# Will this change to a Trainium2 kernel pass its check?

The kernel runs 3 model parts in a row (falcon, hunyuan, whisper) on the 8 cores of one Trainium2 chip. It is written with Tile and Bass and kept as a source tree under src/, which a build step joins into one file. The check builds it, runs it in the instruction-level simulator with the race detector on, and compares the outputs with a reference. The source before the change passes.

## The change

~~~diff
--- a/src/common/arena.py
+++ b/src/common/arena.py
@@ -18,19 +18,19 @@
     at: int
     banks: int = 1
     bufs: int = 1
-def pack(bufs, stages, limit=SBUF_BYTES, tries=2000):
+def pack(bufs, stages, limit=SBUF_BYTES, tries=3000):
     order = {s: i for i, s in enumerate(stages)}
     spans = {b.name: (order[b.first], order[b.last]) for b in bufs}
     sizes = {b.name: -(-b.size // ALIGN) * ALIGN * b.bufs for b in bufs}
+    dice = random.Random(0)
+    weight = {b: sizes[b] * (100 if spans[b] == (0, len(stages) - 1) else 1) for b in sizes}
     best = None
-    for n in range(tries):
-        dice = random.Random(n)
-        weight = {b.name: sizes[b.name] * (1 + (n > 0) * dice.random()) for b in bufs}
-        whole = {b.name: spans[b.name][1] - spans[b.name][0] >= len(stages) - 1 for b in bufs}
-        where = _place(sorted(sizes, key=lambda b: (not whole[b], -weight[b], b)), sizes, spans)
+    for _ in range(tries):
+        tried = {b: w * (1 + (best is not None) * (dice.random() - 0.5)) for b, w in weight.items()}
+        where = _place(sorted(sizes, key=lambda b: (-tried[b], b)), sizes, spans)
         peak = max(where[b] + sizes[b] for b in where)
-        if best is None or peak < best[0]:
-            best = peak, where
+        if best is None or peak <= best[0]:
+            best, weight = (peak, where), tried
         if peak <= limit:
             break
     assert best[0] <= limit, f"arena: needs {best[0]} bytes of {limit}"
--- a/src/common/stream.py
+++ b/src/common/stream.py
@@ -3,11 +3,12 @@
 from src.common.types import BF
 SLOT = 8192
 SLOTS = 8
-def bufs(first, last):
-    return [Buf(f"w.slot{i}", SLOT, first, last) for i in range(SLOTS)]
+MORE = 10
+def bufs(first, last, more_until):
+    return [Buf(f"w.slot{i}", SLOT, first, last if i < SLOTS else more_until) for i in range(MORE)]
 class Load:
-    def __init__(self, stream, number, shape, parts):
-        self.slot = number % SLOTS
+    def __init__(self, stream, slot, shape, parts):
+        self.slot = slot
         self.tile = stream.tiles[self.slot]
         count = 1
         for n in shape[1:]:
@@ -22,13 +23,13 @@
 class Stream:
     def __init__(self, env):
         self.env = env
-        self.tiles = [env.tile(f"w.slot{i}", [128, SLOT // 2], BF) for i in range(SLOTS)]
-        self.loaded = [env.tc.alloc_semaphore(f"loaded{i}") for i in range(SLOTS)]
-        self.planned, self.pending = 0, deque()
-    def plan(self, shape, *parts):
+        self.tiles = [env.tile(f"w.slot{i}", [128, SLOT // 2], BF) for i in range(MORE)]
+        self.loaded = [env.tc.alloc_semaphore(f"loaded{i}") for i in range(MORE)]
+        self.slot, self.pending = -1, deque()
+    def plan(self, shape, *parts, ring=SLOTS):
         parts = [p if isinstance(p, tuple) else (lambda view: view, p) for p in parts]
-        load = Load(self, self.planned, shape, parts)
-        self.planned += 1
+        self.slot = (self.slot + 1) % ring
+        load = Load(self, self.slot, shape, parts)
         self.pending.append(load)
         return load
     def issue(self, count):
--- a/src/falcon/mlp.py
+++ b/src/falcon/mlp.py
@@ -1,13 +1,14 @@
 from src.common.exchange import swap_with_pair
 from src.common.pipeline import contract, expand
+from src.common.stream import MORE, SLOTS
 from src.common.types import ACT, ALU, BF, F32
 from src.falcon import config as C
 PASSES = ((0, 1024, 4), (1024, 512, 8), (1536, 512, 8))
 def plan_loads(env):
     up, down, plan = env.ins["falcon_w_up"], env.ins["falcon_w_down"], env.stream.plan
-    env.kept["f.w_up"] = [plan([128, C.KT, 256], up[:, 256 * m : 256 * m + 256].rearrange("(k p) c -> p k c", p=128)) for m in range(C.FT // 2)]
+    env.kept["f.w_up"] = [plan([128, C.KT, 256], up[:, 256 * m : 256 * m + 256].rearrange("(k p) c -> p k c", p=128), ring=MORE) for m in range(C.FT // 2)]
     env.kept["f.w_down"] = [
-        [plan([128, k, width], down[128 * m : 128 * (m + k), at : at + width].rearrange("(k p) c -> p k c", p=128)) for m in range(0, C.FT, k)]
+        [plan([128, k, width], down[128 * m : 128 * (m + k), at : at + width].rearrange("(k p) c -> p k c", p=128), ring=SLOTS if at else MORE) for m in range(0, C.FT, k)]
         for at, width, k in PASSES
     ]
 def up(env, first, last):
--- a/src/falcon/out.py
+++ b/src/falcon/out.py
@@ -1,11 +1,12 @@
 from src.common.exchange import swap_with_pair
 from src.common.norms import RowStats, center_scale
+from src.common.stream import MORE
 from src.common.transpose import to_columns
 from src.common.types import ALU, BF, F32
 from src.falcon import config as C
 def plan_loads(env):
     w = env.ins["falcon_w_o"].rearrange("(r j p) c -> j p r c", j=2, p=128)
-    env.kept["f.w_o"] = [env.stream.plan([128, 2, C.D], w[j, :, 2 * s : 2 * s + 2, :]) for j in range(2) for s in range(4)]
+    env.kept["f.w_o"] = [env.stream.plan([128, 2, C.D], w[j, :, 2 * s : 2 * s + 2, :], ring=MORE) for j in range(2) for s in range(4)]
 def first_half(env):
     kept = env.kept
     kept["f.o"] = [env.bank(f"f.o{c}", [128, 512], F32) for c in range(4)]
--- a/src/falcon/plan.py
+++ b/src/falcon/plan.py
@@ -1,29 +1,29 @@
 from src.common.arena import Bank, Buf
 from src.falcon import config as C
-STAGES = ["f.norm", "f.qkv", "f.attn", "f.out", "f.norm2", "f.up", "f.down", "f.end"]
+STAGES = ["f.norm", "f.qkv", "f.attn0", "f.attn1", "f.out", "f.norm2", "f.up", "f.down", "f.end"]
 BUFS = [
     Buf("f.vrows", 256, "f.norm", "f.norm"),
     Buf("f.vcols", 512, "f.norm", "f.down"),
-    Buf("f.x", 4096, "f.norm", "f.norm", bufs=4),
-    Buf("f.xn", 4096, "f.norm", "f.norm", bufs=5),
-    *(Buf(f"f.w{n}", C.KT * C.COLS * 2, "f.norm", "f.qkv" if n == "v" else "f.attn") for n in "qkv"),
+    Buf("f.x", 4096, "f.norm", "f.norm", bufs=3),
+    Buf("f.xn", 4096, "f.norm", "f.norm", bufs=4),
+    *(Buf(f"f.w{n}", C.KT * C.COLS * 2, "f.norm", "f.qkv" if n == "v" else "f.attn0") for n in "qkv"),
     Buf("f.ln.stats", 96, "f.norm", "f.norm2", bufs=2),
     Buf("f.ln.mv", 32, "f.norm", "f.norm2", bufs=3),
-    Buf("f.hT", C.KT * C.T * 2, "f.norm", "f.attn"),
-    *(Buf(f"f.{n}{h}", C.T * 2, "f.norm", "f.attn") for n in "qk" for h in range(C.HEADS)),
+    Buf("f.hT", C.KT * C.T * 2, "f.norm", "f.attn0"),
+    *(Buf(f"f.{n}{h}", C.T * 2, "f.norm", "f.attn1") for n in "qk" for h in range(C.HEADS)),
     Buf("f.alibi", 2048, "f.norm", "f.norm"),
-    Buf("f.alibi_part", 3 * 2048, "f.norm", "f.norm"),
+    Buf("f.alibi_part", 3 * 1024, "f.norm", "f.norm"),
     Buf("f.slope", 32, "f.norm", "f.norm", bufs=2),
     Buf("f.iota", 2048, "f.norm", "f.norm"),
-    Buf("f.v", C.TT * C.HEADS * (C.HD + 1) * 2, "f.norm", "f.attn"),
-    *(Buf(f"f.mz{i}", 4 * (C.ROW_MAX + 1) * 2, "f.norm", "f.attn") for i in range(3)),
-    Buf("f.early", 32, "f.attn", "f.attn", bufs=2),
-    Buf("f.p", 8 * 1024, "f.attn", "f.attn", bufs=3),
-    Buf("f.rec", 32, "f.attn", "f.attn", bufs=2),
-    Buf("f.mix", C.TT * 128 * 2, "f.attn", "f.attn", bufs=2),
-    Buf("f.mixT", 2048, "f.attn", "f.out"),
+    Buf("f.v", C.TT * C.HEADS * (C.HD + 1) * 2, "f.norm", "f.attn1"),
+    *(Buf(f"f.mz{i}", 4 * (C.ROW_MAX + 1) * 2, "f.norm", "f.attn1") for i in range(3)),
+    Buf("f.early", 32, "f.attn0", "f.attn1", bufs=2),
+    Buf("f.p", 8 * 1024, "f.attn0", "f.attn1", bufs=3),
+    Buf("f.rec", 32, "f.attn0", "f.attn1", bufs=2),
+    Buf("f.mix", C.TT * 128 * 2, "f.attn0", "f.attn1", bufs=2),
+    Buf("f.mixT", 2048, "f.attn0", "f.out"),
     *(Buf(f"f.mixG{n}", 2048, "f.norm", "f.out") for n in range(2)),
-    Buf("f.xo", 4096, "f.attn", "f.out"),
+    Buf("f.xo", 4096, "f.attn0", "f.out"),
     Buf("f.x2", 8192, "f.out", "h.norm"),
     Buf("f.xn2", 4096, "f.norm2", "f.norm2"),
     Buf("f.h2T", 2 * 4096, "f.out", "f.up"),
--- a/src/falcon/prepare.py
+++ b/src/falcon/prepare.py
@@ -24,17 +24,6 @@
     nc.scalar.dma_start(out=slope[:], in_=env.ins["falcon_slope"].rearrange("(h a) -> h a", a=1))
     slope32 = env.tile("f.slope", [C.HEADS, 1], F32)
     nc.vector.tensor_copy(out=slope32[:], in_=slope[:])
-    part = env.tile("f.alibi_part", [C.HEADS, 3, C.T], BF)
-    for a in range(0, C.T, 512):
-        place = env.tile("f.iota", [C.HEADS, 512], I32)
-        nc.gpsimd.iota(out=place[:], pattern=[[1, 512]], base=a, channel_multiplier=0)
-        term = env.tile("f.alibi", [C.HEADS, 512], F32)
-        nc.gpsimd.tensor_copy(out=term[:], in_=place[:])
-        nc.gpsimd.tensor_scalar(out=term[:], in0=term[:], scalar1=slope32[:, 0:1], scalar2=None, op0=ALU.mult)
-        for i in range(3):
-            nc.gpsimd.tensor_copy(out=part[:, i, a : a + 512], in_=term[:])
-            if i < 2:
-                nc.gpsimd.tensor_tensor(out=term[:], in0=term[:], in1=part[:, i, a : a + 512], op=ALU.subtract)
     q, k = [], []
     for h in range(C.HEADS):
         q.append(env.tile(f"f.q{h}", [128, C.T], BF))
@@ -44,8 +33,19 @@
         nc.gpsimd.memset(q[h][C.ROW_MAX : C.ROW_MAX + 1, :], 0.0)
         nc.gpsimd.memset(k[h][64:128, :], 0.0)
         nc.gpsimd.memset(k[h][C.ROW_MAX : C.ROW_MAX + 1, :], 1.0)
+    for a in range(0, C.T, 512):
+        place = env.tile("f.iota", [C.HEADS, 512], I32)
+        nc.gpsimd.iota(out=place[:], pattern=[[1, 512]], base=a, channel_multiplier=0)
+        term = env.tile("f.alibi", [C.HEADS, 512], F32)
+        nc.gpsimd.tensor_copy(out=term[:], in_=place[:])
+        nc.gpsimd.tensor_scalar(out=term[:], in0=term[:], scalar1=slope32[:, 0:1], scalar2=None, op0=ALU.mult)
+        part = env.tile("f.alibi_part", [C.HEADS, 3, 512], BF)
         for i in range(3):
-            nc.scalar.dma_start(out=k[h][C.ROW_BIAS + i : C.ROW_BIAS + i + 1, :], in_=part[h : h + 1, i, :])
+            nc.gpsimd.tensor_copy(out=part[:, i, :], in_=term[:])
+            if i < 2:
+                nc.gpsimd.tensor_tensor(out=term[:], in0=term[:], in1=part[:, i, :], op=ALU.subtract)
+        for h in range(C.HEADS):
+            nc.scalar.dma_start(out=k[h][C.ROW_BIAS : C.AUG, a : a + 512], in_=part[h : h + 1, :, :])
     v = env.tile("f.v", [128, C.TT, C.HEADS, C.HD + 1], BF)
     nc.gpsimd.memset(v[:, :, :, C.HD : C.HD + 1], 1.0)
     env.kept |= {"f.q": q, "f.k": k, "f.v": v, "f.mz": MaxColumns(env, "f.mz", [128, 4, C.ROW_MAX + 1], 3)}
--- a/src/hunyuan/mem.py
+++ b/src/hunyuan/mem.py
@@ -1,11 +1,12 @@
 from src.common.exchange import all_gather
 from src.common.headnorm import head_rms
+from src.common.stream import MORE
 from src.common.transpose import leave, to_columns
 from src.common.types import BF, F32
 from src.hunyuan import config as C
 def plan_loads(env):
     split = lambda n: env.ins[f"hunyuan_w_{n}"].rearrange("(k p) c -> p k c", p=128)
-    env.kept["h.w_ckv"] = env.stream.plan([128, 2, C.MK, C.COLS], *((lambda view, i=i: view[:, i, :, :], split(n)) for i, n in enumerate(("ck", "cv"))))
+    env.kept["h.w_ckv"] = env.stream.plan([128, 2, C.MK, C.COLS], *((lambda view, i=i: view[:, i, :, :], split(n)) for i, n in enumerate(("ck", "cv"))), ring=MORE)
 def load(env):
     mem = env.kept["h.mem"] = env.tile("h.mem", [128, 2, C.MD], BF)
     env.stream.fill(mem[:], env.ins["hunyuan_mem"].rearrange("(t p) d -> p t d", p=128))
--- a/src/hunyuan/out.py
+++ b/src/hunyuan/out.py
@@ -73,12 +73,16 @@
     _transposed(env, kept["h.cmix"], mixT)
     x2 = kept["h.x2"] = env.tile("h.x2", [C.N, C.D], F32)
     stats = kept["h.stats"] = RowStats(env, "h.ln", C.N, len(C.CHUNKS))
-    for i, c in enumerate(C.CHUNKS):
-        ps = env.bank("h.cops", [C.N, c.stop - c.start], F32)
-        pairs = [env.rows.pair("h.co", C.N, c)]
-        pairs += [(mixT[:, k + j, :], kept["h.w_co"][k // 2][:, j, c]) for k, n in SLOTS for j in range(n)]
-        accumulate(env, ps[:], pairs)
-        nc.vector.tensor_tensor(out=x2[:, c], in0=ps[:], in1=kept["h.x1"][:, c], op=ALU.add)
+    ps = [env.bank(f"h.o{i}", [C.N, c.stop - c.start], F32) for i, c in enumerate(C.CHUNKS)]
+    groups = [(None, [env.rows.pair("h.co", C.N, c) for c in C.CHUNKS])]
+    groups += [(j == n - 1, [(mixT[:, k + j, :], kept["h.w_co"][k // 2][:, j, c]) for c in C.CHUNKS]) for k, n in SLOTS for j in range(n)]
+    for i, (slot_ends, group) in enumerate(groups):
+        for out, (lhsT, rhs) in zip(ps, group):
+            nc.tensor.matmul(out[:], lhsT=lhsT, rhs=rhs, start=i == 0, stop=i == len(groups) - 1)
+        if slot_ends:
+            env.stream.issue(1)
+    for i, (out, c) in enumerate(zip(ps, C.CHUNKS)):
+        nc.vector.tensor_tensor(out=x2[:, c], in0=out[:], in1=kept["h.x1"][:, c], op=ALU.add)
         stats.add(i, x2[:, c])
 def norm2(env):
     h2T = env.tile("h.h2T", [128, 2, C.KT, C.N], BF)
--- a/src/hunyuan/plan.py
+++ b/src/hunyuan/plan.py
@@ -6,7 +6,7 @@
     Buf("h.vcols", 256, "f.qkv", "h.up"),
     Buf("h.gain", 32, "f.qkv", "h.qkv"),
     Buf("h.silu", 64, "f.norm2", "f.norm2", bufs=3),
-    Buf("h.wmod", 2 * C.KT * C.MOD, "f.attn", "f.norm2"),
+    Buf("h.wmod", 2 * C.KT * C.MOD, "f.attn1", "f.norm2"),
     Buf("h.bmod", 2112, "f.norm2", "f.norm2"),
     Buf("h.modrow", 4224, "f.norm2", "f.up"),
     Buf("h.modrows", 512, "f.up", "f.down"),
@@ -76,7 +76,6 @@
     Bank("h.crow", 0, banks=2),
     Bank("h.cC", 2, banks=2, bufs=2),
     Bank("h.cpv", 0, bufs=2),
-    Bank("h.cops", 2, bufs=2),
     Bank("h.up", 0, bufs=4),
     Bank("h.dn", 0, banks=2, bufs=2),
 ]
--- a/src/schedule.py
+++ b/src/schedule.py
@@ -33,7 +33,7 @@
 STAGES = [*f_plan.STAGES, *h_plan.STAGES, *w_plan.STAGES]
 def buffers():
     first, last = STAGES[0], STAGES[-1]
-    shared = [*consts.bufs(first, last), *biasrows.bufs(first, last), *stream.bufs(first, last)]
+    shared = [*consts.bufs(first, last), *biasrows.bufs(first, last), *stream.bufs(first, last, "f.down")]
     return [*shared, *f_plan.BUFS, *h_plan.BUFS, *w_plan.BUFS]
 def arena(tc, stack):
     return Arena(tc, stack, buffers(), [*f_plan.BANKS, *h_plan.BANKS, *w_plan.BANKS], STAGES)
@@ -66,13 +66,13 @@
     f_prepare.rows(env)
     h_prepare.run(env)
     w_prepare.run(env)
-    env.stream.issue(8)
-    h_mod.load(env)
+    env.stream.issue(10)
     f_qkv.queries_keys(env, 0, 512, 512)
     f_qkv.values(env, range(4, 8))
     f_attn.pair(env, 0)
     f_qkv.queries_keys(env, 1, 0, 512)
     f_qkv.queries_keys(env, 1, 512, 512)
+    h_mod.load(env)
     f_attn.pair(env, 1)
     h_mem.load(env)
     w_mem.load(env)
@@ -139,11 +139,8 @@
         h_cross.run(env, filler)
         run_all(filler)
         h_out.cross_out(env)
-        env.stream.issue(3)
         run_all(w_mem.piece(env, 5))
         h_out.norm2(env)
-        with behind_loads(env, env.kept["h.h2T"][:, 1, :, :]):
-            env.stream.issue(3)
         w_attn.operands(env)
         h_mlp.up(env)
         w_attn.load_self(env)
~~~

## Review

The diff adds two stream slots, w.slot8 and w.slot9, and replaces the running index by a slot number in src/common/stream.py. Question: how do issue and the loaded semaphores guard the reuse of a slot in that file?

~~~text
$ cat -n src/common/stream.py | sed -n '1,80p'
1	from collections import deque
2	from src.common.arena import Buf
3	from src.common.types import BF
4	SLOT = 8192
5	SLOTS = 8
6	def bufs(first, last):
7	    return [Buf(f"w.slot{i}", SLOT, first, last) for i in range(SLOTS)]
8	class Load:
9	    def __init__(self, stream, number, shape, parts):
10	        self.slot = number % SLOTS
11	        self.tile = stream.tiles[self.slot]
12	        count = 1
13	        for n in shape[1:]:
14	            count *= n
15	        names = "abcd"[: len(shape) - 1]
16	        flat = self.tile[0 : shape[0], 0:count]
17	        self.view = flat.rearrange(f"p ({' '.join(names)}) -> p {' '.join(names)}", **dict(zip(names, shape[1:])))
18	        self.parts = parts
19	        self.section, self.count = None, 0
20	    def __getitem__(self, index):
21	        return self.view[index]
22	class Stream:
23	    def __init__(self, env):
24	        self.env = env
25	        self.tiles = [env.tile(f"w.slot{i}", [128, SLOT // 2], BF) for i in range(SLOTS)]
26	        self.loaded = [env.tc.alloc_semaphore(f"loaded{i}") for i in range(SLOTS)]
27	        self.planned, self.pending = 0, deque()
28	    def plan(self, shape, *parts):
29	        parts = [p if isinstance(p, tuple) else (lambda view: view, p) for p in parts]
30	        load = Load(self, self.planned, shape, parts)
31	        self.planned += 1
32	        self.pending.append(load)
33	        return load
34	    def issue(self, count):
35	        for _ in range(count):
36	            load = self.pending.popleft()
37	            for where, src in load.parts:
38	                self.fill(where(load.view), src)
39	    def fill(self, part, src):
40	        self.env.nc.sync.dma_start(out=part, in_=src)
~~~

The lines show that issue only starts DMAs on nc.sync into the slot tile; they show no wait, and no use of the loaded semaphores, of section or of count. The schedule hunks change the issues. Question: in which order do planning, issues and stages stand in src/schedule.py?

~~~text
$ cat -n src/schedule.py | sed -n '28,107p'
28	from src.whisper import mem as w_mem
29	from src.whisper import mlp as w_mlp
30	from src.whisper import out as w_out
31	from src.whisper import plan as w_plan
32	from src.whisper import prepare as w_prepare
33	STAGES = [*f_plan.STAGES, *h_plan.STAGES, *w_plan.STAGES]
34	def buffers():
35	    first, last = STAGES[0], STAGES[-1]
36	    shared = [*consts.bufs(first, last), *biasrows.bufs(first, last), *stream.bufs(first, last)]
37	    return [*shared, *f_plan.BUFS, *h_plan.BUFS, *w_plan.BUFS]
38	def arena(tc, stack):
39	    return Arena(tc, stack, buffers(), [*f_plan.BANKS, *h_plan.BANKS, *w_plan.BANKS], STAGES)
40	def _plan_loads(env):
41	    f_out.plan_loads(env)
42	    h_mem.plan_loads(env)
43	    f_mlp.plan_loads(env)
44	    h_qkv.plan_loads(env)
45	    h_out.plan_loads(env)
46	    h_mlp.plan_loads(env)
47	def run(env):
48	    consts.build(env)
49	    env.stream = Stream(env)
50	    env.rows = BiasRows(env)
51	    _plan_loads(env)
52	    f_norm.load(env, [0, 1])
53	    f_prepare.run(env)
54	    f_qkv.load(env, "q")
55	    f_norm.load(env, [2, 3])
56	    f_qkv.load(env, "k")
57	    f_qkv.load(env, "v")
58	    f_norm.run(env, [0, 1])
59	    f_norm.run(env, [2, 3])
60	    f_norm.load(env, [4, 5, 6, 7])
61	    f_prepare.score_operands(env)
62	    f_qkv.queries_keys(env, 0, 0, 256)
63	    f_qkv.queries_keys(env, 0, 256, 256)
64	    f_qkv.values(env, range(0, 4))
65	    f_norm.run(env, [4, 5, 6, 7])
66	    f_prepare.rows(env)
67	    h_prepare.run(env)
68	    w_prepare.run(env)
69	    env.stream.issue(8)
70	    h_mod.load(env)
71	    f_qkv.queries_keys(env, 0, 512, 512)
72	    f_qkv.values(env, range(4, 8))
73	    f_attn.pair(env, 0)
74	    f_qkv.queries_keys(env, 1, 0, 512)
75	    f_qkv.queries_keys(env, 1, 512, 512)
76	    f_attn.pair(env, 1)
77	    h_mem.load(env)
78	    w_mem.load(env)
79	    w_mem.begin(env)
80	    with pe_order(env):
81	        f_out.first_half(env)
82	        env.stream.issue(4)
83	        h_mem.turn(env)
84	        f_out.run(env)
85	        mod = h_mod.run(env)
86	        next(mod)
87	        weave(f_out.norm(env), mod)
88	        run_all(mod)
89	        with behind_loads(env, env.kept["f.h2T"][:, 1, :, :]):
90	            env.stream.issue(4)
91	        h_mod.share(env)
92	        mem = h_mem.run(env)
93	        next(mem)
94	        env.stream.issue(1)
95	        f_mlp.up(env, 0, 4)
96	        run_all(mem)
97	        f_mlp.up(env, 4, 32)
98	        h_mod.fetch(env)
99	        f_mlp.down(env, 0)
100	        for i in (0, 1, 2):
101	            w_mem.fetch(env, i)
102	        h_qkv.operands(env)
103	        h_norm.begin(env)
104	        f_mlp.finish(env, 0)
105	        h_norm.add(env, 0)
106	        h_norm.add(env, 1)
107	        f_mlp.down(env, 1)
~~~

The stream file left open who waits on loaded semaphores; the diff's last schedule hunk removes two groups of three issues and a behind_loads section near line 139. Question: what follows cross_out up to the end, and where do further issues stand?

~~~text
$ cat -n src/schedule.py | sed -n '108,185p'
108	        f_mlp.down(env, 2, 0, 24, refill=False)
109	        h_mod.columns(env)
110	        f_mlp.finish(env, 1)
111	        h_norm.add(env, 2)
112	        h_norm.run(env)
113	        f_mlp.down(env, 2, 24, 32, refill=False)
114	        f_mlp.finish(env, 2)
115	        for i in (0, 1):
116	            run_all(w_mem.piece(env, i))
117	            w_mem.fetch(env, i + 3)
118	        with behind_sends(env, env.kept["h.hG"]):
119	            f_finish.run(env)
120	        with behind_loads(env, env.kept["h.hG"]):
121	            env.stream.issue(4)
122	        h_qkv.run(env)
123	        env.stream.issue(2)
124	        with behind_loads(env, env.kept["h.q"][0]):
125	            f_finish.store(env)
126	        h_mod.gates(env)
127	        h_cross.operands(env)
128	        filler = w_mem.piece(env, 2, on_act=False)
129	        h_attn.run(env, filler)
130	        run_all(filler)
131	        w_mem.fetch(env, 5)
132	        h_out.run(env)
133	        filler = w_mem.piece(env, 3)
134	        run_all(filler)
135	        h_out.turn(env)
136	        h_out.cross_q(env)
137	        env.stream.issue(6)
138	        filler = w_mem.piece(env, 4, on_act=False)
139	        h_cross.run(env, filler)
140	        run_all(filler)
141	        h_out.cross_out(env)
142	        env.stream.issue(3)
143	        run_all(w_mem.piece(env, 5))
144	        h_out.norm2(env)
145	        with behind_loads(env, env.kept["h.h2T"][:, 1, :, :]):
146	            env.stream.issue(3)
147	        w_attn.operands(env)
148	        h_mlp.up(env)
149	        w_attn.load_self(env)
150	        w_out.load(env)
151	        w_attn.load_cross(env)
152	        w_mlp.load(env)
153	    with pe_order(env, DVE_):
154	        for i in range(3):
155	            h_mlp.down(env, i)
156	            w_layer.take(env, i)
157	        w_layer.begin(env)
158	    w_layer.run(env)
~~~

The stages show issues of 8, 4, 4 and 1, then f_mlp.up and f_mlp.down, with refill=False in pass 2. With two rings, a refill could write a slot still unread. Question: which loads do up and down of src/falcon/mlp.py read, and where do they ask for a refill?

~~~text
$ cat -n src/falcon/mlp.py | sed -n '1,70p'
1	from src.common.exchange import swap_with_pair
2	from src.common.pipeline import contract, expand
3	from src.common.types import ACT, ALU, BF, F32
4	from src.falcon import config as C
5	PASSES = ((0, 1024, 4), (1024, 512, 8), (1536, 512, 8))
6	def plan_loads(env):
7	    up, down, plan = env.ins["falcon_w_up"], env.ins["falcon_w_down"], env.stream.plan
8	    env.kept["f.w_up"] = [plan([128, C.KT, 256], up[:, 256 * m : 256 * m + 256].rearrange("(k p) c -> p k c", p=128)) for m in range(C.FT // 2)]
9	    env.kept["f.w_down"] = [
10	        [plan([128, k, width], down[128 * m : 128 * (m + k), at : at + width].rearrange("(k p) c -> p k c", p=128)) for m in range(0, C.FT, k)]
11	        for at, width, k in PASSES
12	    ]
13	def up(env, first, last):
14	    kept = env.kept
15	    h2T, cols = kept["f.h2T"], kept["f.cols"]
16	    if first == 0:
17	        kept["f.hid"] = env.tile("f.hid", [128, C.FT, 2, 128], BF)
18	    hid = kept["f.hid"]
19	    banks = [env.bank("f.up", [128, 2, 128], F32)[:] for _ in range(4)]
20	    expand(
21	        env, kept["f.w_up"], banks, range(first, last), 2,
22	        lhsT=lambda load, t, k: load[:, k, 128 * (t % 2) : 128 * (t % 2) + 128],
23	        rhs=[h2T[:, :, k, :] for k in range(C.KT)],
24	        out=lambda t: hid[:, t, :, :],
25	        func=ACT.Gelu_apprx_tanh,
26	        bias=lambda t: cols["b_up"][:, t : t + 1],
27	        refills=lambda t: t % 2,
28	    )
29	def down(env, n, first=0, last=C.FT, refill=True):
30	    nc, kept = env.nc, env.kept
31	    hid, x2 = kept["f.hid"], kept["f.x2"]
32	    at, width, k = PASSES[n]
33	    cuts = [slice(a, a + 512) for a in range(0, width, 512)]
34	    if first == 0:
35	        kept["f.dn"] = env.bank(f"f.dn{n}", [128, 2, width], F32)
36	    ps = kept["f.dn"]
37	    begin = [(ps[:, 1, c], *env.rows.pair("f.down", 128, slice(at + c.start, at + c.stop))) for c in cuts] if first == 0 else []
38	    def sums(load, t):
39	        return [(ps[:, who, c], hid[:, t, 1 - who, :], load[:, t % k, c], who == 1) for who in range(2) for c in cuts]
40	    def empty(s, step):
41	        part = kept["f.part"] = env.tile(f"f.part{n}", [128, width], BF)
42	        s.wait(nc.scalar, "pe", step)
43	        s.step("act", nc.scalar.copy(out=part[:], in_=ps[:, 0, :]), part, ps)
44	        side = x2[:, at : at + width]
45	        s.wait(nc.vector, "pe", step)
46	        s.step("dve", nc.vector.tensor_tensor(out=side, in0=ps[:, 1, :], in1=side, op=ALU.add), side, ps)
47	    contract(env, kept["f.w_down"][n], k, range(first, last), C.FT - 1, begin, sums, lambda t: int(refill and t % k == k - 1), empty if last == C.FT else None)
48	    if last == C.FT:
49	        got = kept[f"f.got{n}"] = env.tile(f"f.got{n}", [128, width], BF)
50	        swap_with_pair(env, got[:], kept["f.part"][:])
51	def finish(env, n):
52	    kept = env.kept
53	    at, width, _ = PASSES[n]
54	    side = slice(at, at + width)
55	    if n == 0:
56	        kept["f.y0"] = env.tile("f.y0", [128, C.D], BF)
57	    env.nc.vector.tensor_tensor(out=kept["f.y0"][:, side], in0=kept["f.x2"][:, side], in1=kept[f"f.got{n}"][:], op=ALU.add)
~~~

The diff's src/falcon/mlp.py hunk shows expand and contract imported from src/common/pipeline.py. Question: does that file issue a new load after each slot's last read, and which semaphore waits does it set around the slots?

~~~text
$ cat -n src/common/pipeline.py | sed -n '1,80p'
1	from src.common.types import ACT
2	class Section:
3	    def __init__(self, env):
4	        self.env = env
5	        if "sems" not in env.kept:
6	            env.kept["sems"] = {e: env.tc.alloc_semaphore(f"{e}_steps") for e in ("pe", "act", "dve")}
7	        self.sems = env.kept["sems"]
8	        self.steps = dict.fromkeys(self.sems, 0)
9	        self.loads = {}
10	        self.used = {}
11	        self.done, self.last = {}, {}
12	    def __enter__(self):
13	        self.critical = self.env.tc.tile_critical(done=self.done)
14	        self.critical.__enter__()
15	        return self
16	    def __exit__(self, *error):
17	        if error[0] is None:
18	            for tile, at in self.last.values():
19	                for sem, count in at.items():
20	                    self.done.setdefault((sem, count), []).append(tile)
21	        return self.critical.__exit__(*error)
22	    def touch(self, sem, count, *views):
23	        for view in views:
24	            tile = view.tensor.ap()
25	            self.last.setdefault(view.tensor.name, (tile, {}))[1][sem] = count
26	    def step(self, engine, instruction, *views):
27	        instruction.then_inc(self.sems[engine], 1)
28	        self.steps[engine] += 1
29	        self.touch(self.sems[engine], self.steps[engine], *views)
30	        return self.steps[engine]
31	    def wait(self, engine, other, step):
32	        if step > 0:
33	            engine.wait_ge(self.sems[other], step)
34	    def ready(self, load):
35	        if load.section is self:
36	            self.env.nc.tensor.wait_ge(self.env.stream.loaded[load.slot], load.count)
37	    def used_up(self, load, step):
38	        self.used[load.slot] = step
39	    def refill(self, count=1):
40	        stream, sync = self.env.stream, self.env.nc.sync
41	        for _ in range(count):
42	            if not stream.pending:
43	                return
44	            load = stream.pending.popleft()
45	            self.wait(sync, "pe", self.used.get(load.slot, 0))
46	            for where, src in load.parts:
47	                sync.dma_start(out=where(load.view), in_=src).then_inc(stream.loaded[load.slot], 16)
48	                self.loads[load.slot] = self.loads.get(load.slot, 0) + 16
49	            load.section, load.count = self, self.loads[load.slot]
50	            self.touch(stream.loaded[load.slot], load.count, load.view)
51	def expand(env, loads, banks, tiles, per_load, lhsT, rhs, out, func, bias, refills):
52	    nc = env.nc
53	    with Section(env) as s:
54	        for t in tiles:
55	            load = loads[t // per_load]
56	            if t % per_load == 0:
57	                s.ready(load)
58	            n = t - tiles[0]
59	            ps = banks[n % len(banks)]
60	            s.wait(nc.tensor, "act", n - len(banks) + 1)
61	            pairs = [(lhsT(load, t, k), r) for k, r in enumerate(rhs)]
62	            for k, (a, b) in enumerate(pairs):
63	                mm = nc.tensor.matmul(ps, lhsT=a, rhs=b, start=k == 0, stop=k == len(pairs) - 1)
64	            at = s.step("pe", mm, load.view, *rhs)
65	            s.used_up(load, at)
66	            s.wait(nc.scalar, "pe", at)
67	            s.step("act", nc.scalar.activation(out=out(t), in_=ps, func=func, bias=bias(t)), ps, out(t), bias(t))
68	            s.refill(refills(t))
69	def contract(env, loads, per_load, tiles, last_tile, begin, sums, refills, finish=None):
70	    nc = env.nc
71	    with Section(env) as s:
72	        for out, a, b in begin:
73	            nc.tensor.matmul(out, lhsT=a, rhs=b, start=True, stop=False)
74	            s.touch(s.sems["pe"], 1, out, a, b)
75	        for n, t in enumerate(tiles):
76	            load = loads[t // per_load]
77	            if n == 0 or t % per_load == 0:
78	                s.ready(load)
79	            views = [load.view]
80	            for out, a, b, started in sums(load, t):
~~~

Lines 31 to 50 of src/common/pipeline.py show that a refill waits for the used-up step of its own target slot in the same section, and skips the wait if that entry is missing. The ring change from 10 to 8 opens such a hazard. Question: how does contract order its last reads, used_up and refills?

~~~text
$ cat -n src/common/pipeline.py | sed -n '69,125p'
69	def contract(env, loads, per_load, tiles, last_tile, begin, sums, refills, finish=None):
70	    nc = env.nc
71	    with Section(env) as s:
72	        for out, a, b in begin:
73	            nc.tensor.matmul(out, lhsT=a, rhs=b, start=True, stop=False)
74	            s.touch(s.sems["pe"], 1, out, a, b)
75	        for n, t in enumerate(tiles):
76	            load = loads[t // per_load]
77	            if n == 0 or t % per_load == 0:
78	                s.ready(load)
79	            views = [load.view]
80	            for out, a, b, started in sums(load, t):
81	                mm = nc.tensor.matmul(out, lhsT=a, rhs=b, start=t == 0 and not started, stop=t == last_tile)
82	                views += [out, a]
83	            at = s.step("pe", mm, *views)
84	            s.used_up(load, at)
85	            s.refill(refills(t))
86	        if finish:
87	            finish(s, at)
~~~

The count of loads at the ring change also depends on C.FT, and on anything else that takes from the pending queue. Question: where over src/ are FT set, refills or issue called, and loads planned?

~~~text
$ grep -rnE '\bFT\b *=|refill|stream\.issue|\bplan\(|stream\.plan|pending|SLOTS|\bSection\(|env\.stream\b' src
src/hunyuan/config.py:11:FT = FF_CORE // 128
src/hunyuan/mem.py:8:    env.kept["h.w_ckv"] = env.stream.plan([128, 2, C.MK, C.COLS], *((lambda view, i=i: view[:, i, :, :], split(n)) for i, n in enumerate(("ck", "cv"))))
src/hunyuan/mem.py:11:    env.stream.fill(mem[:], env.ins["hunyuan_mem"].rearrange("(t p) d -> p t d", p=128))
src/hunyuan/mlp.py:6:    up, down, plan = env.ins["hunyuan_w_up"], env.ins["hunyuan_w_down"], env.stream.plan
src/hunyuan/mlp.py:7:    env.kept["h.w_up"] = [plan([128, C.KT, 256], up[:, 256 * m : 256 * m + 256].rearrange("(k p) c -> p k c", p=128)) for m in range(C.FT // 2)]
src/hunyuan/mlp.py:9:        [plan([128, 8, c.stop - c.start], down[1024 * m : 1024 * m + 1024, c].rearrange("(k p) c -> p k c", p=128)) for m in range(C.FT // 8)]
src/hunyuan/mlp.py:24:        refills=lambda t: t % 2,
src/hunyuan/mod.py:8:    env.stream.fill(w[:], env.ins["hunyuan_w_mod"].rearrange("(k p) c -> p k c", p=128))
src/hunyuan/mod.py:18:    env.stream.fill(bias[:], env.ins["hunyuan_b_mod"].rearrange("(a d) -> a d", a=1))
src/hunyuan/mod.py:35:        env.stream.fill(rows[C.KT * i : C.KT * i + C.KT, :], flat[C.D * j : C.D * j + C.D].rearrange("(k p) -> k p", p=128))
src/hunyuan/mod.py:42:        env.stream.fill(gate[:], src.to_broadcast([C.N, C.D]))
src/hunyuan/qkv.py:9:    plan = env.stream.plan
src/hunyuan/qkv.py:10:    env.kept["h.w_qk"] = plan([128, 2, C.KT, C.COLS], *((lambda view, i=i: view[:, i, :, :], split(n)) for i, n in enumerate("qk")))
src/hunyuan/qkv.py:11:    env.kept["h.w_v"] = plan([128, C.KT, C.COLS], split("v"))
src/hunyuan/out.py:11:SLOTS = [(k, min(2, C.KT - k)) for k in range(0, C.KT, 2)]
src/hunyuan/out.py:13:    kept, plan, w = env.kept, env.stream.plan, env.ins["hunyuan_w_o"]
src/hunyuan/out.py:23:        kept["h.w_o"].append(plan([128, C.MINE, C.D], *parts))
src/hunyuan/out.py:26:        kept[f"h.w_{name}"] = [plan([128, n, C.D], w[128 * k : 128 * (k + n), :].rearrange("(j p) c -> p j c", p=128)) for k, n in SLOTS]
src/hunyuan/out.py:45:            env.stream.issue(1)
src/hunyuan/out.py:61:        pairs += [(x1T[:, k + j, :], kept["h.w_cq"][k // 2][:, j, side]) for k, n in SLOTS for j in range(n)]
src/hunyuan/out.py:79:        pairs += [(mixT[:, k + j, :], kept["h.w_co"][k // 2][:, j, c]) for k, n in SLOTS for j in range(n)]
src/whisper/config.py:10:FT = FF_CORE // 128
src/whisper/mem.py:11:        env.stream.fill(t[:, i, :, :], env.ins[f"whisper_w_{n}"].rearrange("(k p) c -> p k c", p=128)[:, :, bass.ds(at, C.COLS)])
src/whisper/mem.py:26:    env.stream.fill(mem[:], env.ins["whisper_mem"][ITEM * i : ITEM * i + ITEM, :].rearrange("(t p) d -> p t d", p=128))
src/whisper/mlp.py:8:    env.stream.fill(up[:], env.ins["whisper_w_up"].rearrange("(k p) c -> p k c", p=128))
src/whisper/mlp.py:10:    env.stream.fill(down[:], env.ins["whisper_w_down"].rearrange("(k p) c -> p k c", p=128))
src/whisper/out.py:11:        env.stream.fill(w[:, i, :, :], env.ins[f"whisper_w_{n}"].rearrange("(k p) c -> p k c", p=128))
src/schedule.py:49:    env.stream = Stream(env)
src/schedule.py:69:    env.stream.issue(8)
src/schedule.py:82:        env.stream.issue(4)
src/schedule.py:90:            env.stream.issue(4)
src/schedule.py:94:        env.stream.issue(1)
src/schedule.py:108:        f_mlp.down(env, 2, 0, 24, refill=False)
src/schedule.py:113:        f_mlp.down(env, 2, 24, 32, refill=False)
src/schedule.py:121:            env.stream.issue(4)
src/schedule.py:123:        env.stream.issue(2)
src/schedule.py:137:        env.stream.issue(6)
src/schedule.py:142:        env.stream.issue(3)
src/schedule.py:146:            env.stream.issue(3)
src/common/stream.py:5:SLOTS = 8
(70 lines in all)
~~~

Contract refills right after a step (lines 83 to 85), in down after a load's last step (src/falcon/mlp.py line 47), waiting on the target slot's entry. The grep's first forty lines gave FT for hunyuan and whisper, not falcon, and show no second guard for a slot. Question: what is falcon's FT, which decides the slot counts?

~~~text
$ grep -rnE '^(FT|FF|FF_CORE|KT|D|T|TT|HEADS|HD|AUG|ROW|COLS|CHUNKS|N|MOD|MINE|[A-Z_, ]+) *=' src
src/hunyuan/norm.py:6:CUTS = ((0, 512), (512, 1024), (1024, C.D))
src/hunyuan/cross.py:5:GROUPS = 4
src/hunyuan/config.py:1:T = 768
src/hunyuan/config.py:2:N = 96
src/hunyuan/config.py:3:D = 1408
src/hunyuan/config.py:4:KT = D // 128
src/hunyuan/config.py:5:HEADS = 16
src/hunyuan/config.py:6:MINE = 2
src/hunyuan/config.py:7:HD = 88
src/hunyuan/config.py:8:COLS = MINE * HD
src/hunyuan/config.py:9:FF = 6144
src/hunyuan/config.py:10:FF_CORE = FF // 2
src/hunyuan/config.py:11:FT = FF_CORE // 128
src/hunyuan/config.py:12:MEM, MD = 256, 1024
src/hunyuan/config.py:13:MK = MD // 128
src/hunyuan/config.py:14:MOD = 6 * D // 8
src/hunyuan/config.py:15:EPS = 1e-6
src/hunyuan/config.py:16:SCALE = 0.106600358
src/hunyuan/config.py:17:ROW_MAX = 96
src/hunyuan/config.py:18:AUG = 97
src/hunyuan/config.py:19:QT = T // 128
src/hunyuan/config.py:20:CHUNKS = (slice(0, 512), slice(512, 1024), slice(1024, D))
src/hunyuan/config.py:21:ALL = ("core_a", "core_b", "hbm")
src/hunyuan/config.py:22:SHARDS = {
src/hunyuan/attn.py:8:CUTS = ((0, 512), (512, C.T))
src/hunyuan/attn.py:9:Q = C.T // 2
src/hunyuan/attn.py:10:QT = Q // 128
src/hunyuan/attn.py:11:UNITS = [(h, half) for h in range(C.MINE) for half in range(2)]
src/hunyuan/plan.py:3:STAGES = ["h.norm", "h.qkv", "h.attn", "h.out", "h.cq", "h.cross", "h.co", "h.norm2", "h.up", "h.down", "h.end"]
src/hunyuan/plan.py:4:BUFS = [
src/hunyuan/plan.py:57:BANKS = [
src/hunyuan/mod.py:5:PART = C.MOD // 3
src/hunyuan/qkv.py:12:SENT = 96
src/hunyuan/out.py:10:QUAD = 4 * C.HD
src/hunyuan/out.py:11:SLOTS = [(k, min(2, C.KT - k)) for k in range(0, C.KT, 2)]
src/whisper/config.py:1:N = 96
src/whisper/config.py:2:D = 1280
src/whisper/config.py:3:KT = D // 128
src/whisper/config.py:4:MINE = 3
src/whisper/config.py:5:HD = 64
(110 lines in all)
~~~

The hunks change the arena's search and end w.slot8 and w.slot9 at f.down, so bytes may pass to later tiles. Question: how does src/common/arena.py place buffers and banks?

~~~text
$ cat -n src/common/arena.py | sed -n '1,80p'
1	import math
2	import random
3	from dataclasses import dataclass
4	import concourse.bass as bass
5	ALIGN = 32
6	BANK = 2048
7	SBUF_BYTES = 212_800
8	@dataclass(frozen=True)
9	class Buf:
10	    name: str
11	    size: int
12	    first: str
13	    last: str
14	    bufs: int = 1
15	@dataclass(frozen=True)
16	class Bank:
17	    name: str
18	    at: int
19	    banks: int = 1
20	    bufs: int = 1
21	def pack(bufs, stages, limit=SBUF_BYTES, tries=2000):
22	    order = {s: i for i, s in enumerate(stages)}
23	    spans = {b.name: (order[b.first], order[b.last]) for b in bufs}
24	    sizes = {b.name: -(-b.size // ALIGN) * ALIGN * b.bufs for b in bufs}
25	    best = None
26	    for n in range(tries):
27	        dice = random.Random(n)
28	        weight = {b.name: sizes[b.name] * (1 + (n > 0) * dice.random()) for b in bufs}
29	        whole = {b.name: spans[b.name][1] - spans[b.name][0] >= len(stages) - 1 for b in bufs}
30	        where = _place(sorted(sizes, key=lambda b: (not whole[b], -weight[b], b)), sizes, spans)
31	        peak = max(where[b] + sizes[b] for b in where)
32	        if best is None or peak < best[0]:
33	            best = peak, where
34	        if peak <= limit:
35	            break
36	    assert best[0] <= limit, f"arena: needs {best[0]} bytes of {limit}"
37	    return best[1]
38	def _place(names, sizes, spans):
39	    placed, where = [], {}
40	    for name in names:
41	        (lo, hi), size, at = spans[name], sizes[name], 0
42	        for start, end, first, last in sorted(placed):
43	            if first <= hi and lo <= last and start < at + size and at < end:
44	                at = end
45	        placed.append((at, at + size, lo, hi))
46	        where[name] = at
47	    return where
48	class Arena:
49	    def __init__(self, tc, stack, bufs, banks, stages):
50	        self.bufs = {b.name: b for b in bufs}
51	        self.banks = {b.name: b for b in banks}
52	        assert len(self.bufs) == len(bufs) and len(self.banks) == len(banks), "arena: a name is used twice"
53	        self.where = pack(bufs, stages)
54	        self.sbuf = stack.enter_context(tc.tile_pool(name="arena", bufs=1))
55	        self.psum = stack.enter_context(tc.tile_pool(name="banks", bufs=1, space=bass.MemoryType.PSUM))
56	    def tile(self, name, shape, dtype):
57	        b = self.bufs[name]
58	        size = -(-b.size // ALIGN) * ALIGN
59	        return _view(self.sbuf, name, shape, dtype, size, b.bufs, self.where[name])
60	    def bank(self, name, shape, dtype):
61	        b = self.banks[name]
62	        return _view(self.psum, name, shape, dtype, b.banks * BANK, b.bufs, b.at * BANK)
63	def _view(pool, name, shape, dtype, size, bufs, offset):
64	    count = math.prod(shape[1:])
65	    assert count * dtype_size(dtype) <= size, f"arena: {name} {shape} does not fit {size} bytes"
66	    label = name.replace(".", "_")
67	    flat = pool.tile([128, size // dtype_size(dtype)], dtype, name=label, tag=label, bufs=bufs, offset=offset)
68	    names = "abcd"[: len(shape) - 1]
69	    spread = f"p ({' '.join(names)}) -> p {' '.join(names)}"
70	    return flat[0 : shape[0], 0:count].rearrange(spread, **dict(zip(names, shape[1:])))
71	def dtype_size(dtype):
72	    return 2 if "bfloat16" in str(dtype) else 4
~~~

The diff replaces the bank h.cops by banks h.o0 and on in cross_out and issues one load after each slot. Question: which readers and issues in src/hunyuan/out.py surround those banks and slots?

~~~text
$ cat -n src/hunyuan/out.py | sed -n '8,84p'
8	from src.hunyuan import config as C
9	from src.hunyuan.norm import shifted
10	QUAD = 4 * C.HD
11	SLOTS = [(k, min(2, C.KT - k)) for k in range(0, C.KT, 2)]
12	def plan_loads(env):
13	    kept, plan, w = env.kept, env.stream.plan, env.ins["hunyuan_w_o"]
14	    kept["h.w_o"] = []
15	    for r in range(8):
16	        parts = []
17	        for h in range(C.MINE):
18	            first = C.HD * (C.MINE * r + h)
19	            rows = min(128, C.D - first)
20	            parts.append((lambda view, h=h, rows=rows: view[0:rows, h, :], w[first : first + rows, :]))
21	            if rows < 128:
22	                parts.append((lambda view, h=h, rows=rows: view[rows:128, h, :], w[0 : 128 - rows, :]))
23	        kept["h.w_o"].append(plan([128, C.MINE, C.D], *parts))
24	    for name in ("cq", "co"):
25	        w = env.ins[f"hunyuan_w_{name}"]
26	        kept[f"h.w_{name}"] = [plan([128, n, C.D], w[128 * k : 128 * (k + n), :].rearrange("(j p) c -> p j c", p=128)) for k, n in SLOTS]
27	def _transposed(env, x, out, blocks=range(C.KT)):
28	    for k in blocks:
29	        ps = env.bank("h.tr", [128, C.N], BF)
30	        env.nc.tensor.transpose(out=ps[:], in_=x[:, 128 * k : 128 * k + 128], identity=env.consts.ident[: C.N, : C.N])
31	        leave(env, out[:, k, :], ps[:], on_act=k % 2)
32	def run(env):
33	    nc, kept = env.nc, env.kept
34	    mixG, w = kept["h.mixG"], kept["h.w_o"]
35	    x1 = kept["h.x1"] = env.tile("h.x1", [C.N, C.D], F32)
36	    x1b = kept["h.x1b"] = env.tile("h.x1b", [C.N, C.D], BF)
37	    x1T = kept["h.x1T"] = env.tile("h.x1T", [128, C.KT, C.N], BF)
38	    ps = [env.bank(f"h.o{i}", [C.N, c.stop - c.start], F32) for i, c in enumerate(C.CHUNKS)]
39	    groups = [[env.rows.pair("h.o", C.N, c) for c in C.CHUNKS]]
40	    groups += [[(mixG[:, r, h, :], w[r][:, h, c]) for c in C.CHUNKS] for r in range(8) for h in range(C.MINE)]
41	    for i, group in enumerate(groups):
42	        for out, (lhsT, rhs) in zip(ps, group):
43	            nc.tensor.matmul(out[:], lhsT=lhsT, rhs=rhs, start=i == 0, stop=i == len(groups) - 1)
44	        if i and i % C.MINE == 0:
45	            env.stream.issue(1)
46	    for out, c in zip(ps, C.CHUNKS):
47	        nc.vector.tensor_tensor(out=x1[:, c], in0=out[:], in1=kept["h.m2"][:, c], op=ALU.mult)
48	        nc.vector.tensor_tensor(out=x1[:, c], in0=x1[:, c], in1=kept["f.y0"][0 : C.N, c], op=ALU.add)
49	        nc.scalar.copy(out=x1b[:, c], in_=x1[:, c])
50	def turn(env):
51	    for c in C.CHUNKS:
52	        _transposed(env, env.kept["h.x1b"], env.kept["h.x1T"], range(c.start // 128, c.stop // 128))
53	def cross_q(env):
54	    nc, kept = env.nc, env.kept
55	    x1T = kept["h.x1T"]
56	    cq = kept["h.cq"]
57	    def project(g):
58	        side = slice(QUAD * g, QUAD * g + QUAD)
59	        ps = env.bank("h.cqps", [C.N, 4, C.HD], F32)
60	        pairs = [env.rows.pair("h.cq", C.N, side)]
61	        pairs += [(x1T[:, k + j, :], kept["h.w_cq"][k // 2][:, j, side]) for k, n in SLOTS for j in range(n)]
62	        accumulate(env, ps[:].rearrange("p h d -> p (h d)"), pairs)
63	        return head_rms(env, "h.rms2", ps[:], C.EPS)
64	    def turn(q, g):
65	        pt = env.bank("h.cqT", [C.HD, 4, C.N], BF)
66	        for h in range(4):
67	            nc.tensor.transpose(out=pt[:, h, :], in_=q[:, h, :], identity=env.consts.ident[: C.N, : C.N])
68	        leave(env, cq[0 : C.HD, 4 * g : 4 * g + 4, :], pt[:], on_act=True)
69	    one_behind((lambda g=g: project(g), lambda q, g=g: turn(q, g)) for g in range(4))
70	def cross_out(env):
71	    nc, kept = env.nc, env.kept
72	    mixT = env.tile("h.cmixT", [128, C.KT, C.N], BF)
73	    _transposed(env, kept["h.cmix"], mixT)
74	    x2 = kept["h.x2"] = env.tile("h.x2", [C.N, C.D], F32)
75	    stats = kept["h.stats"] = RowStats(env, "h.ln", C.N, len(C.CHUNKS))
76	    for i, c in enumerate(C.CHUNKS):
77	        ps = env.bank("h.cops", [C.N, c.stop - c.start], F32)
78	        pairs = [env.rows.pair("h.co", C.N, c)]
79	        pairs += [(mixT[:, k + j, :], kept["h.w_co"][k // 2][:, j, c]) for k, n in SLOTS for j in range(n)]
80	        accumulate(env, ps[:], pairs)
81	        nc.vector.tensor_tensor(out=x2[:, c], in0=ps[:], in1=kept["h.x1"][:, c], op=ALU.add)
82	        stats.add(i, x2[:, c])
83	def norm2(env):
84	    h2T = env.tile("h.h2T", [128, 2, C.KT, C.N], BF)
~~~

Falcon's FT was not in the forty lines, but schedule lines 108 and 113 end pass 2 at tile 32. Arena fixes offsets; run in src/hunyuan/out.py issues one load after every second weight group, inside its loop over seventeen groups. In down pass 0, load 3 in slot 8 would refill slot 0, held by load 5. Question: how is tile_critical's inside ordered?

~~~text
$ grep -rnE 'tile_critical|[Rr]ace.?detect|race condition|detect_race' docs
(library or docs, not printed)
~~~

The w_o hunk keeps slots 0 to 7, and schedule line 82 issues four loads after first_half. Question: does src/falcon/out.py read w_o loads 0 to 3 in first_half, ahead of the issue that now writes slots 0 to 3, and the rest in run?

~~~text
$ cat -n src/falcon/out.py | sed -n '7,45p'
7	    w = env.ins["falcon_w_o"].rearrange("(r j p) c -> j p r c", j=2, p=128)
8	    env.kept["f.w_o"] = [env.stream.plan([128, 2, C.D], w[j, :, 2 * s : 2 * s + 2, :]) for j in range(2) for s in range(4)]
9	def first_half(env):
10	    kept = env.kept
11	    kept["f.o"] = [env.bank(f"f.o{c}", [128, 512], F32) for c in range(4)]
12	    groups = [[env.rows.pair("f.o", 128, _side(c)) for c in range(4)]]
13	    groups += zip(*(_heads(env, 0, c) for c in range(4)))
14	    for i, group in enumerate(groups):
15	        for ps, (lhsT, rhs) in zip(kept["f.o"], group):
16	            env.nc.tensor.matmul(ps[:], lhsT=lhsT, rhs=rhs, start=i == 0, stop=False)
17	def run(env):
18	    nc, kept = env.nc, env.kept
19	    xo = kept["f.xo"]
20	    x2 = kept["f.x2"] = env.tile("f.x2", [128, C.D], F32)
21	    stats = kept["f.stats"] = RowStats(env, "f.ln", 128, 4)
22	    for c, ps in enumerate(kept["f.o"]):
23	        for i, (lhsT, rhs) in enumerate(_heads(env, 1, c)):
24	            nc.tensor.matmul(ps[:], lhsT=lhsT, rhs=rhs, start=False, stop=i == 7)
25	        nc.vector.tensor_tensor(out=x2[:, _side(c)], in0=ps[:], in1=xo[:, _side(c)], op=ALU.add)
26	        stats.add(c, x2[:, _side(c)])
27	def _side(c):
28	    return slice(512 * c, 512 * c + 512)
29	def _heads(env, j, c):
30	    return [(env.kept[f"f.mixG{j}"][:, r, :], env.kept["f.w_o"][4 * j + r // 2][:, r % 2, _side(c)]) for r in range(8)]
31	def norm(env):
32	    kept = env.kept
33	    x2, cols = kept["f.x2"], kept["f.cols"]
34	    mv = kept["f.stats"].finish(C.EPS)
35	    xn = env.tile("f.xn2", [128, C.D], BF)
36	    h2T = env.tile("f.h2T", [128, 2, C.KT, 128], BF)
37	    for c in range(4):
38	        side = slice(512 * c, 512 * c + 512)
39	        center_scale(env, xn[:, side], x2[:, side], mv, 128)
40	        for k in range(4 * c, 4 * c + 4):
41	            to_columns(env, "f.tr2", h2T[:, 0, k, :], [xn[:, 128 * k : 128 * k + 128]], cols["g_m"][:, k : k + 1], cols["b_m"][:, k : k + 1], on_act=k % 2)
42	        yield
43	    swap_with_pair(env, h2T[:, 1, :, :], h2T[:, 0, :, :])
44	    kept["f.h2T"] = h2T
~~~

src/falcon/out.py reads w_o loads 0 to 3 in first_half and 4 to 7 in run, so those issues follow their readers. The grep pointed to lines 118 to 128 of the Tile page, which say that Tile puts no waits of its own between the instructions of a critical section's body. Still open: whether the arena fits, the users of banks h.o0 to h.o2, and later tiles on the bytes of slots 8 and 9. Question: does the check report the unguarded refill?

## Verdict

1. The change runs ten slots for w_o, ckv, f.w_up and down pass 0, then eight. Before, load i+8 used load i's slot.
2. Plan order: w_o 0-7 (slots 0-7), ckv 8 (8), up 9-24 (9, 0-9, 0-4), pass 0 25-32 (5-9, 0-2), pass 1 33-36 (3-6), pass 2 37-40 (7, 0-2).
3. Issues before up: 10+4+4+1 = 19, loads 0-18. Up refills after each of 16 loads, giving 19-34. Contract refills after each pass 0 load (mlp.py line 47), still one for one, in slots 8 and 9 as well.
4. After load 28 (slot 8) comes load 38 into slot 0, held by load 30, unread. Section.refill (pipeline.py line 45) waits on used.get(0, 0), which is 0, so it sets no wait on pe_steps. Load 30 belongs to the earlier section, so ready (line 35) waits for nothing. Between the instructions of one tile_critical body Tile puts no waits of its own. DMA write and matmul reads are unordered: the race detector likely fires. Load 39 does the same to load 31 in slot 1.
5. The surplus of two persists: pass 1 and the issue of four before h_qkv.run also reach unread slots.
6. Closed: w_o reads precede issues (out.py lines 9-30). Open: arena peak (pack asserts), banks h.o0 to h.o2, bytes after slots 8 and 9, the moved h_mod.load, the alibi DMA. The refill weighs most: likely a data race, with wrong values behind it.

Forecast: data race.

## The check

~~~text
tile_stack_falcon_hunyuan_whisper.py: 46 modules, 2097 lines
E   concourse.bass_interp.WorkerRaceCondition: Worker process crashed during simulation: 1 (exit code 1), 2 (exit code 1), 3 (exit code 1), 4 (exit code 1), 5 (exit code 1), 6 (exit code 1), 7 (exit code 1), 8 (exit code 1)
E   Worker 1 raised bass_rust.RaceCondition: Single-core race (core 0)
E   WRITE(w_slot0_120) without proper synchronization with prior op READ(w_slot0_120) which is PE instruction #2449, but this WRITE is only synchronized with PE instructions through #2414. The current op is SDMA packets on HWDGE queue of SP (qSPDynamicHW) engines 0,1,2,3,4,5,6,7,8,9,10,11,12,13,14,15 (#97 on engine 0).
E   Prior Instruction I-2933 :  PE Matmult out=[dt.float32@f_dn0_2838_set+1024:[[2048, 128], [1, 512]]] in=[dt.bfloat16@w_slot0_120_set:[[4096, 128], [1, 512]], dt.bfloat16@f_hid_2132_set+5120:[[8192, 128], [1, 128]]] start_tensor_calc=False stop_tensor_calc=False tile_size=(128, 128) tile_position=(0, 0)  layer=timed_kernel
E   Current Instruction I-2913 :  SP DMACopy wait:S[loaded0]>=32 out=[dt.bfloat16@w_slot0_120_set:[[4096, 128], [512, 8], [1, 512]]] in=[dt.bfloat16@falcon_w_down_set+2098688:[[2048, 128], [262144, 8], [1, 512]]] queue=qSPDynamicHW mode=Copy oob_is_err=True cce_op=AluOpType.bypass single_packet=False ant_dge_precooked=True  update:S[loaded0]+=16 layer=timed_kernel
E   Prior READ AP: PhysicalAccessPattern(ap=[[4096, 128], [1, 512]], offset=0, dtype=dt.bfloat16, dynamic_ap_info=None, memref='w_slot0_120', memsetref='w_slot0_120_set', shape_register=None, bass_ap=None)
E   Current WRITE AP: PhysicalAccessPattern(ap=[[4096, 128], [512, 8], [1, 512]], offset=0, dtype=dt.bfloat16, dynamic_ap_info=None, memref='w_slot0_120', memsetref='w_slot0_120_set', shape_register=None, bass_ap=None)
E   Shadow view of prior READ:953
E   Shadow view of current WRITE:1637
E   Prior Instruction Traceback:
E     File "test_sim_stack_falcon_hunyuan_whisper.py", line 1161, in test_tile_stack_falcon_hunyuan_whisper
E       _rtest()
E     File "test_sim_stack_falcon_hunyuan_whisper.py", line 867, in test_tile_stack_falcon_hunyuan_whisper
E       _ret = tile_stack_falcon_hunyuan_whisper_kernel(tc, ins, outs)
E     File "src/main.py:12, in tile_stack_falcon_hunyuan_whisper_kernel
E       schedule__run(env)
E     File "src/schedule.py:99, in schedule__run
E       falcon_mlp__down(env, 0)
E     File "src/falcon/mlp.py:48, in falcon_mlp__down
E       common_pipeline__contract(env, kept["f.w_down"][n], k, range(first, last), falcon_config__FT - 1, begin, sums, lambda t: int(refill and t % k == k - 1), empty if last == falcon_config__FT else None)
E     File "src/common/pipeline.py:81, in common_pipeline__contract
E       mm = nc.tensor.matmul(out, lhsT=a, rhs=b, start=t == 0 and not started, stop=t == last_tile)
E   Current Instruction Traceback:
E     File "test_sim_stack_falcon_hunyuan_whisper.py", line 1161, in test_tile_stack_falcon_hunyuan_whisper
E       _rtest()
E     File "test_sim_stack_falcon_hunyuan_whisper.py", line 867, in test_tile_stack_falcon_hunyuan_whisper
E       _ret = tile_stack_falcon_hunyuan_whisper_kernel(tc, ins, outs)
E     File "src/main.py:12, in tile_stack_falcon_hunyuan_whisper_kernel
E       schedule__run(env)
E     File "src/schedule.py:99, in schedule__run
E       falcon_mlp__down(env, 0)
E     File "src/falcon/mlp.py:48, in falcon_mlp__down
E       common_pipeline__contract(env, kept["f.w_down"][n], k, range(first, last), falcon_config__FT - 1, begin, sums, lambda t: int(refill and t % k == k - 1), empty if last == falcon_config__FT else None)
E     File "src/common/pipeline.py:85, in common_pipeline__contract
E       s.refill(refills(t))
E     File "src/common/pipeline.py:47, in refill
E       sync.dma_start(out=where(load.view), in_=src).then_inc(stream.loaded[load.slot], 16)
E   caused by RuntimeError: in instruction I-2913: OpDebugInfo(OpDebugInfoData { op_name: None, tensorizer_id: None, filename: Some("tile_stack_falcon_hunyuan_whisper.py"), lineno: Some(547), bass_funcname: Some("common_pipeline__Section.refill"), kernel_name: Some("test_tile_stack_falcon_hunyuan_whisper:timed_kernel"), 
E   (The other workers' errors are in this exception's `raised`, and on stderr.)
1 failed
~~~

## Finding the cause

The check reports the race in down pass 0: the DMA of pipeline.py line 47 writes w_slot0 without being ordered after a read by the matmul of line 81. A cure could skip the refill for loads whose slot is outside the eight. Question: where do the changed files use SLOTS, MORE and slot numbers, and is SLOTS already imported in src/falcon/mlp.py?

~~~text
$ grep -rnE 'SLOTS|MORE|\.slot\b|refill and' src
src/hunyuan/mem.py:3:from src.common.stream import MORE
src/hunyuan/mem.py:9:    env.kept["h.w_ckv"] = env.stream.plan([128, 2, C.MK, C.COLS], *((lambda view, i=i: view[:, i, :, :], split(n)) for i, n in enumerate(("ck", "cv"))), ring=MORE)
src/hunyuan/out.py:11:SLOTS = [(k, min(2, C.KT - k)) for k in range(0, C.KT, 2)]
src/hunyuan/out.py:26:        kept[f"h.w_{name}"] = [plan([128, n, C.D], w[128 * k : 128 * (k + n), :].rearrange("(j p) c -> p j c", p=128)) for k, n in SLOTS]
src/hunyuan/out.py:61:        pairs += [(x1T[:, k + j, :], kept["h.w_cq"][k // 2][:, j, side]) for k, n in SLOTS for j in range(n)]
src/hunyuan/out.py:78:    groups += [(j == n - 1, [(mixT[:, k + j, :], kept["h.w_co"][k // 2][:, j, c]) for c in C.CHUNKS]) for k, n in SLOTS for j in range(n)]
src/common/stream.py:5:SLOTS = 8
src/common/stream.py:6:MORE = 10
src/common/stream.py:8:    return [Buf(f"w.slot{i}", SLOT, first, last if i < SLOTS else more_until) for i in range(MORE)]
src/common/stream.py:11:        self.slot = slot
src/common/stream.py:12:        self.tile = stream.tiles[self.slot]
src/common/stream.py:26:        self.tiles = [env.tile(f"w.slot{i}", [128, SLOT // 2], BF) for i in range(MORE)]
src/common/stream.py:27:        self.loaded = [env.tc.alloc_semaphore(f"loaded{i}") for i in range(MORE)]
src/common/stream.py:28:        self.slot, self.pending = -1, deque()
src/common/stream.py:29:    def plan(self, shape, *parts, ring=SLOTS):
src/common/stream.py:31:        self.slot = (self.slot + 1) % ring
src/common/stream.py:32:        load = Load(self, self.slot, shape, parts)
src/common/pipeline.py:36:            self.env.nc.tensor.wait_ge(self.env.stream.loaded[load.slot], load.count)
src/common/pipeline.py:38:        self.used[load.slot] = step
src/common/pipeline.py:45:            self.wait(sync, "pe", self.used.get(load.slot, 0))
src/common/pipeline.py:47:                sync.dma_start(out=where(load.view), in_=src).then_inc(stream.loaded[load.slot], 16)
src/common/pipeline.py:48:                self.loads[load.slot] = self.loads.get(load.slot, 0) + 16
src/common/pipeline.py:49:            load.section, load.count = self, self.loads[load.slot]
src/common/pipeline.py:50:            self.touch(stream.loaded[load.slot], load.count, load.view)
src/falcon/mlp.py:3:from src.common.stream import MORE, SLOTS
src/falcon/mlp.py:9:    env.kept["f.w_up"] = [plan([128, C.KT, 256], up[:, 256 * m : 256 * m + 256].rearrange("(k p) c -> p k c", p=128), ring=MORE) for m in range(C.FT // 2)]
src/falcon/mlp.py:11:        [plan([128, k, width], down[128 * m : 128 * (m + k), at : at + width].rearrange("(k p) c -> p k c", p=128), ring=SLOTS if at else MORE) for m in range(0, C.FT, k)]
src/falcon/mlp.py:48:    contract(env, kept["f.w_down"][n], k, range(first, last), C.FT - 1, begin, sums, lambda t: int(refill and t % k == k - 1), empty if last == C.FT else None)
src/falcon/out.py:3:from src.common.stream import MORE
src/falcon/out.py:9:    env.kept["f.w_o"] = [env.stream.plan([128, 2, C.D], w[j, :, 2 * s : 2 * s + 2, :], ring=MORE) for j in range(2) for s in range(4)]
~~~

Yes: src/falcon/mlp.py line 3 imports SLOTS, each Load carries its slot, and line 48 refills after every load of pass 0, including those in slots 8 and 9, which the ring of eight no longer uses. Question: does the kernel pass if those two loads ask for no refill?

The message names a DMA write of w_slot0 from pipeline.py line 47, not ordered after the matmul read of line 81; both come from f_mlp.down(env, 0). With ring=MORE in plan_loads, pass 0 occupies slots 5 to 9 and 0 to 2; pass 1 takes 3 to 6 and pass 2 takes 7, 0, 1, 2. Line 48 of mlp.py still asks for one refill per load. After the load in slot 8, the pending head is the second load of pass 2, in slot 0, where pass 0's sixth load is unread. Section.refill waits for used.get(0, 0), so it sets no wait on pe_steps. The drop from ten to eight slots needs two refills fewer; the change to ring=SLOTS if at else MORE set this off.

~~~diff
--- a/src/falcon/mlp.py
+++ b/src/falcon/mlp.py
@@ -45,7 +45,8 @@
         side = x2[:, at : at + width]
         s.wait(nc.vector, "pe", step)
         s.step("dve", nc.vector.tensor_tensor(out=side, in0=ps[:, 1, :], in1=side, op=ALU.add), side, ps)
-    contract(env, kept["f.w_down"][n], k, range(first, last), C.FT - 1, begin, sums, lambda t: int(refill and t % k == k - 1), empty if last == C.FT else None)
+    loads = kept["f.w_down"][n]
+    contract(env, loads, k, range(first, last), C.FT - 1, begin, sums, lambda t: int(refill and t % k == k - 1 and loads[t // k].slot < SLOTS), empty if last == C.FT else None)
     if last == C.FT:
         got = kept[f"f.got{n}"] = env.tile(f"f.got{n}", [128, width], BF)
         swap_with_pair(env, got[:], kept["f.part"][:])
~~~

Likely passes. Pass 0 then refills six times and pass 1 four times, each into the slot just used up, so the later issues again meet emptied slots. The arena, the banks of cross_out and the bytes after slots 8 and 9 were not all worked through, so another fault there remains possible.

~~~text
tile_stack_falcon_hunyuan_whisper.py: 46 modules, 2098 lines
Relative error of output 0 in the simulator: 4.730e-03
Relative error of output 1 in the simulator: 5.083e-03
Relative error of output 2 in the simulator: 6.662e-03
1 passed
~~~

## Why

In src/falcon/mlp.py the change plans down pass 0 on the ring of ten slots and the later passes on eight, but line 48 still asked for one refill per load. After the pass 0 load in slot 8, the next pending load belonged to w.slot0, where the sixth load of pass 0 was still to be read. Section.refill in src/common/pipeline.py found no used-up step for slot 0 and set no wait on pe_steps. The check raised RaceCondition on w_slot0, in down pass 0. With the refills after slots 8 and 9 left out, the check passed.

In the source before the change and in the version that passed, each refill in the down passes went into the slot just used up; in the version that failed, at least one went into a slot still to be read.

Read before the verdict: src/common/stream.py:1-80, src/schedule.py:28-107, src/schedule.py:108-185, src/falcon/mlp.py:1-70, src/common/pipeline.py:1-80, src/common/pipeline.py:69-125, src/common/arena.py:1-80, src/hunyuan/out.py:8-84, src/falcon/out.py:7-45.
